# Will this change to a Trainium2 kernel pass its check?

The kernel runs 3 model parts in a row (falcon, hunyuan, whisper) on the 8 cores of one Trainium2 chip. It is written with Tile and Bass and kept as a source tree under src/, which a build step joins into one file. The check builds it, runs it in the instruction-level simulator with the race detector on, and compares the outputs with a reference. The source before the change passes.

## The change

~~~diff
--- a/src/hunyuan/ffn.py
+++ b/src/hunyuan/ffn.py
@@ -96,7 +96,7 @@
             if tt == 0:
                 k.outg[tt].share(k.exchange, o[:], "sent")
             else:
-                k.outg[tt].to_rank0(k.exchange, o[:], own=True, group="down")
+                k.outg[tt].to_rank0(k.exchange, o[:], own=True, group="rows")
     def settle(self):
         self.k.exchange.settle("down")
     def store(self, *tts):
--- a/src/schedule.py
+++ b/src/schedule.py
@@ -23,7 +23,7 @@
     down = Down(h)
     hunyuan.ffn_up(h, down, turn, load_next=lambda: load_whisper(w), load_between=lambda ap: load_k(w, ap))
     tiles = [*hunyuan.down_tiles(h), *whisper.receive_tiles(w)]
-    program.exchange.open(Block(tiles, 11 + 20))
+    program.exchange.open(Block(tiles, 11 + 21))
     whisper.take_rows(w, h.outg[0])
     whisper.start(w)
     whisper.to_x1(w, down)
--- a/src/whisper/loads.py
+++ b/src/whisper/loads.py
@@ -56,9 +56,9 @@
 def up_weights(k):
     landed(k)
     k.w_up = weight(k, "w_up", UP, 2, frame="up")
-    loads = k.w_up.loads()
-    return [loads[n : n + 2] for n in range(0, len(loads), 2)]
-def down_weights(k):
+    return [k.w_up.loads()[0:2], k.w_up.loads()[2:3]]
+def last_weights(k):
     k.w_down = weight(k, "w_down", D, 1, NM, frame="down")
-    return [[load] for load in k.w_down.loads()]
+    down = k.w_down.loads()
+    return [k.w_up.loads()[3:], down[0:2], down[2:3], down[3:4], down[4:5]]
 
--- a/src/whisper/plan.py
+++ b/src/whisper/plan.py
@@ -8,7 +8,7 @@
     co_projection, cross_mix, cross_norm, cross_out, cross_q, cross_q_tiles, cross_qc_tile, cross_scores,
     cross_exp, cross_max, cross_spread, cross_transpose, fold_cq, gather_cmix, spread_cq, swap_cq,
 )
-from src.whisper.loads import down_weights, late_weights, load_rest, up_weights
+from src.whisper.loads import last_weights, late_weights, load_rest, up_weights
 from src.whisper.mlp import exchange_partials, final_residual, gather_output, mlp, reduce_columns, up_bias
 from src.whisper.project import o_projection, residual, residual_columns
 from src.whisper.self_attn import (
@@ -94,32 +94,32 @@
     self_mix_transpose(k, (2,))
     self_mix(k, (2,))
     gather_mixC(k)
+    k.bg.loads += up_weights(k)
     k.res1 = residual(k, k.xb, 4, 0, "res1")
-    run("K10 K11 K20 K21")
+    half, total, rows = down.steps(2)
+    run("K10")
+    half()
+    run("K11 K20")
+    total()
+    run("K21")
+    rows()
     run("M0 norms")
     o_projection(k, lambda: run("T30 T31"), lambda: run("T40 K30"), lambda: run("K31"))
 def to_cross_mix(k, down):
     bg, run = k.bg, k.bg.run
+    down.settle()
     down.send(4)
-    bg.loads += up_weights(k)
-    steps = down.steps(2)
+    bg.loads += last_weights(k)
     run("T41")
     fold_cq(k)
     run("M2 K40")
     swap_k(k, 0, 4)
     run("K41")
     spread_cq(k)
-    steps.pop(0)()
-    run("T50 T51")
-    steps.pop(0)()
-    run("v_bias K50 K51")
-    steps.pop(0)()
-    down.deliver(2)
-    run("M4")
+    run("T50 T51 v_bias K50 K51 M4")
     bg.settle()
     swap_k(k, 4, 6)
-    down.settle()
-    bg.loads += down_weights(k)
+    down.deliver(2)
     cross_q(k, lambda: run("V00"))
     run("V01 V10")
     swap_cq(k)
~~~

## Review

The diff moves the to_rank0 deliveries of the Down tiles other than tile 0 from group "down" to group "rows" in src/hunyuan/ffn.py and runs the steps of tile 2 earlier in src/whisper/plan.py. This look at src/hunyuan/ffn.py around the hunk asks what steps(2), settle, send and deliver do, and which groups and tiles they name.

~~~text
$ cat -n src/hunyuan/ffn.py | sed -n '40,119p'
40	            meanwhile[kt]()
41	    for ht in range(HT):
42	        up_finish(k, ups[ht], 0, ht)
43	@scoped
44	def up_second(k, ht):
45	    up = k.bank("up", [128, 8, HALF], F32)
46	    up_matmul(k, up, 1, ht)
47	    up_finish(k, up, 1, ht)
48	class Down:
49	    def __init__(self, k):
50	        self.k, self.parts, self.rows = k, {}, {}
51	        self.ran = lambda last: None
52	        self.units = {f"D{tt}{c}": (lambda tt=tt, c=c: self.chunk(tt, c)) for tt in range(NT) for c in range(3)}
53	    def chunk(self, tt, c):
54	        k, nc = self.k, self.k.nc
55	        if c == 0:
56	            key, plus = (("part", 0), ("part", 2816), ("part", 5632), ("recv", 0), ("recv0", 0), ("recv0", 0))[tt]
57	            self.parts[tt] = k.at(key, [128, D], BF, "part", plus=plus)
58	        part, cols = self.parts[tt], slice(512 * c, min(512 * c + 512, D))
59	        d = k.bank("dn", [128, 512], F32)[:, 0:cols.stop - cols.start]
60	        self.ran(k.wdn.moving(nc, d, lambda ht: k.hid[tt // 3][:, tt % 3, ht, :], cols))
61	        return lambda: copy(nc, ACT, part[:, cols], d)
62	    def send(self, tt):
63	        k, how = self.k, dict(rearrange="R p (S n) -> S p R n", sizes={"n": SL})
64	        with k.nc.named_scope(f"down_send{tt}"):
65	            k.exchange.broadcast(k.recv[tt][:], self.parts[tt][:], "down" if tt else "sent", **how)
66	    def tile(self, tt):
67	        with self.k.nc.named_scope(f"down_tile{tt}"):
68	            for c in range(3):
69	                self.chunk(tt, c)()
70	        self.send(tt)
71	    def finish(self, tt):
72	        for step in self.steps(tt):
73	            step()
74	        self.deliver(tt)
75	    def steps(self, tt):
76	        k, nc = self.k, self.k.nc
77	        r, cell = k.recv[tt], {}
78	        def half():
79	            cell["t4"] = k.t4.next()
80	            nc.vector.tensor_tensor(cell["t4"][:], r[:, 0:4, :], r[:, 4:8, :], ALU.add)
81	            if tt:
82	                hold(nc.sync, r[:])
83	        def total():
84	            t4 = cell["t4"]
85	            nc.vector.tensor_tensor(t4[:, 0:2, :], t4[:, 0:2, :], t4[:, 2:4, :], ALU.add)
86	            nc.vector.tensor_tensor(t4[:, 0, :], t4[:, 0, :], t4[:, 1, :], ALU.add)
87	        def rows():
88	            t4, o = cell["t4"], k.o.next()
89	            self.rows[tt] = o
90	            nc.vector.tensor_tensor(t4[:, 1, :], t4[:, 0, :], k.gsl[:], ALU.mult)
91	            nc.vector.tensor_tensor(o[:], t4[:, 1, :], k.x2tok[:, tt, :], ALU.add)
92	        return [under(nc, f"down_finish{tt}", step) for step in (half, total, rows)]
93	    def deliver(self, tt):
94	        k, o = self.k, self.rows[tt]
95	        with k.nc.named_scope(f"down_deliver{tt}"):
96	            if tt == 0:
97	                k.outg[tt].share(k.exchange, o[:], "sent")
98	            else:
99	                k.outg[tt].to_rank0(k.exchange, o[:], own=True, group="down")
100	    def settle(self):
101	        self.k.exchange.settle("down")
102	    def store(self, *tts):
103	        k = self.k
104	        with k.nc.named_scope("down_store"):
105	            for _, rank in arms(k.tc, ENG.SP):
106	                if rank == 0:
107	                    for tt in tts:
108	                        k.outg[tt].store(k.nc.sync, k.out[block(tt), :])
~~~

src/hunyuan/ffn.py showed that, for tt above 0, send broadcasts into k.recv on group "down", half reads k.recv[tt] and calls hold on it with nc.sync, and deliver calls k.outg[tt].to_rank0 with k.exchange. This look, from the exchange that lines 65 and 99 name, asks how src/common/exchange.py counts a group.

~~~text
$ cat -n src/common/exchange.py | sed -n '1,80p'
1	from concourse import bass
2	from contextlib import ExitStack
3	from typing import NamedTuple, Sequence
4	from src.common.base import CHIP, NC
5	from src.common.topology import address_of, arms, mask_of, reaching
6	class Block(NamedTuple):
7	    tiles: list
8	    slots: int
9	class Move(NamedTuple):
10	    lanes: Sequence
11	    pieces: list
12	    @staticmethod
13	    def of(lanes, src, to):
14	        return Move(lanes, [(src, to)])
15	def arrivals(plan, rank):
16	    moves = [move for sender in range(NC) for move in plan(sender)]
17	    return sum(len(m.lanes) for m in moves if any(to == rank for _, dsts in m.pieces for to, _ in dsts))
18	class Group:
19	    def __init__(self, slot):
20	        self.slot, self.due, self.sources = slot, dict.fromkeys(range(NC), 0), {r: [] for r in range(NC)}
21	    def sent(self, rank, count, aps):
22	        self.due[rank] += count
23	        self.sources[rank] += aps
24	class Exchange:
25	    def __init__(self, tc, stack):
26	        self.tc, self.nc = tc, tc.nc
27	        self.cc = self.block = None
28	        stack.push(self._leave)
29	    def _leave(self, failed, *_):
30	        if failed is None:
31	            self.close()
32	    def open(self, block):
33	        self.close()
34	        self.block = ExitStack()
35	        opened = self.tc.collective(replica_groups=CHIP, sems=block.slots, shared_outs=[t[:] for t in block.tiles])
36	        self.cc = self.block.enter_context(opened)
37	        self.slots, self.groups = list(self.cc.sems), {}
38	    def close(self):
39	        if self.block is not None:
40	            for name in self.groups:
41	                self.settle(name)
42	            self.block.close()
43	        self.block = None
44	    def slot(self):
45	        return self.slots.pop(0)
46	    def _group(self, name):
47	        if name is None:
48	            return None, {}
49	        if name not in self.groups:
50	            self.groups[name] = Group(self.slot())
51	        return self.groups[name], dict(local_sem=self.groups[name].slot)
52	    def broadcast(self, out, src, group=None, alone=False, **pattern):
53	        slot = self.slot()
54	        group, local = self._group(group)
55	        count = self.cc.remote_dma_broadcast_einops(out, src, remote_sem=slot, **pattern, **local)
56	        for rank in range(NC) if group else ():
57	            group.sent(rank, self.nc.gpsimd.remote_dma_broadcast_local_sem_inc, [src])
58	        self.cc.wait_inc(slot, count, acquire=[out], block_collective=alone)
59	    def send(self, slot, plan, group=None, then=None, engines=()):
60	        group, local = self._group(group)
61	        seen = set()
62	        for arm, rank in arms(self.tc, *engines):
63	            taken, moves, sources = 0, [], []
64	            for lanes, pieces in plan(rank):
65	                mask = mask_of(lanes)
66	                assert not mask & taken, (rank, lanes)
67	                taken |= mask
68	                aimed = []
69	                for src, dsts in pieces:
70	                    to = [(dst, address_of(arm, core, lanes)) for core, dst in dsts]
71	                    aimed.append(([src], [bass.Dst(dst, rid=pa.rid, pnc=pa.pnc, write_sem=slot.sem) for dst, pa in to]))
72	                    sources.append(src)
73	                if len(aimed) == 1:
74	                    moves.append(bass.RemoteDMATransfer(dma_engine_mask=mask, srcs=aimed[0][0], dsts=aimed[0][1]))
75	                else:
76	                    how = dict(pieces=aimed, alu_op=bass.HOSTGEN_ALU_COPY)
77	                    moves.append(bass.RemoteDMATransfer(dma_engine_mask=mask, **how))
78	            if moves:
79	                self.cc.remote_dma_fused(moves, **local)
80	            if rank not in seen and group:
~~~

Lines 46-51 and 52-58 of src/common/exchange.py showed one slot taken per new group name and one per broadcast, with the broadcast source counted on the group. The rest of the file, where send goes on and settle lies, is read to learn what a settle waits for.

~~~text
$ cat -n src/common/exchange.py | sed -n '80,150p'
80	            if rank not in seen and group:
81	                group.sent(rank, bin(taken).count("1"), sources)
82	            seen.add(rank)
83	            if then:
84	                then(rank)
85	    def deliver(self, plan, group, aps):
86	        slot, due = self.slot(), [arrivals(plan, rank) for rank in range(NC)]
87	        assert len(set(due)) == 1, due
88	        self.send(slot, plan, group)
89	        self.arrived(slot, due[0], aps)
90	    def pair(self, moves, group):
91	        by_parity = [moves(0), moves(1)]
92	        share = 16 // len(by_parity[0])
93	        def plan(rank):
94	            return [
95	                Move(range(n * share, (n + 1) * share), [(src, [(rank ^ flip, dst)]) for dst, src in pieces])
96	                for n, (flip, pieces) in enumerate(by_parity[rank % 2])
97	            ]
98	        self.deliver(plan, group, [dst for parity in by_parity for _, pieces in parity for dst, _ in pieces])
99	    def to_rank0(self, place, src, lanes=reaching, group=None, own=False, then=None, engines=()):
100	        slot = self.slot()
101	        senders = range(0 if own else 1, NC)
102	        def plan(rank):
103	            return [Move.of(lanes(rank, 0), src, [(0, place(rank))])] if rank in senders else []
104	        def arrived(rank):
105	            if rank == 0:
106	                self.arrived(slot, arrivals(plan, 0), [place(r) for r in senders])
107	                if then:
108	                    then()
109	        self.send(slot, plan, group, arrived, engines)
110	    def arrived(self, slot, count, aps):
111	        self.cc.wait_inc(slot, count, acquire=aps)
112	    def settle(self, name):
113	        group = self.groups[name]
114	        due, group.due = group.due, dict.fromkeys(range(NC), 0)
115	        if not any(due.values()):
116	            return
117	        sources, group.sources = group.sources, {r: [] for r in range(NC)}
118	        if len(set(due.values())) == 1:
119	            every = []
120	            for ap in (ap for r in range(NC) for ap in sources[r]):
121	                if not any(ap is one for one in every):
122	                    every.append(ap)
123	            self._settled(group, due[0], every)
124	            return
125	        for _, rank in arms(self.tc):
126	            if due[rank]:
127	                self._settled(group, due[rank], sources[rank])
128	    def _settled(self, group, count, aps):
129	        self.cc.wait_inc(group.slot, count, acquire_for_writing=aps, block_collective=True)
~~~

The diff moves the calls of down.steps(2), down.settle and down.deliver(2) within src/whisper/plan.py, around down.send(4). This look at the plan around those hunks asks in which order the sends, the receives and the background runs stand before the change.

~~~text
$ cat -n src/whisper/plan.py | sed -n '50,129p'
50	    down.ran = lambda last: setattr(k, "last", last)
51	    run, warm = k.bg.run, lambda n, bank=4: keep_warm(k, n, bank)
52	    down.tile(1)
53	    k.lnA, out = feature_columns(k, k.rowsA, "lnA", "lnA", F32)
54	    out()
55	    qkv_bias(k)
56	    hold(k.nc.sync, k.x)
57	    load_rest(k)
58	    more_constants(k)
59	    ln1_normalize(k)
60	    run("D20 D21 D22")
61	    ln1_transpose(k)
62	    out = residual_columns(k)
63	    project_qkv(k, 0)
64	    project_qkv(k, 1)
65	    out()
66	    evacuate_qk(k)
67	    k.bg.settle()
68	    swap_c(k)
69	    down.send(2)
70	    project_qkv(k, 2)
71	    k.bg.loads += late_weights(k)
72	    self_transposes(k)
73	    run("D30")
74	    self_scores(k, 0)
75	    self_scores(k, 1)
76	    evacuate_v(k)
77	    run("D31 D32")
78	    self_softmax(k, 0)
79	    self_softmax(k, 1)
80	    k.bg.settle()
81	    down.send(3)
82	    self_mix_transpose(k, (0, 1))
83	    self_mix(k, (0, 1))
84	    gather_mixO(k)
85	    row_tables(k)
86	    late_constants(k)
87	    down.finish(1)
88	    run("D40 D41")
89	    self_transposes_c(k)
90	    run("D42")
91	    self_scores(k, 2)
92	    run("k_bias own K00 K01")
93	    self_softmax(k, 2)
94	    self_mix_transpose(k, (2,))
95	    self_mix(k, (2,))
96	    gather_mixC(k)
97	    k.res1 = residual(k, k.xb, 4, 0, "res1")
98	    run("K10 K11 K20 K21")
99	    run("M0 norms")
100	    o_projection(k, lambda: run("T30 T31"), lambda: run("T40 K30"), lambda: run("K31"))
101	def to_cross_mix(k, down):
102	    bg, run = k.bg, k.bg.run
103	    down.send(4)
104	    bg.loads += up_weights(k)
105	    steps = down.steps(2)
106	    run("T41")
107	    fold_cq(k)
108	    run("M2 K40")
109	    swap_k(k, 0, 4)
110	    run("K41")
111	    spread_cq(k)
112	    steps.pop(0)()
113	    run("T50 T51")
114	    steps.pop(0)()
115	    run("v_bias K50 K51")
116	    steps.pop(0)()
117	    down.deliver(2)
118	    run("M4")
119	    bg.settle()
120	    swap_k(k, 4, 6)
121	    down.settle()
122	    bg.loads += down_weights(k)
123	    cross_q(k, lambda: run("V00"))
124	    run("V01 V10")
125	    swap_cq(k)
126	    cross_q_tiles(k)
127	    bg.settle()
128	    k.kv = "kv_late"
129	    k.res2 = residual(k, k.x1f, 5, 2, "res2", more=6)
~~~

Lines 112-129 of exchange.py showed that settle waits for the group's whole due count, with sources acquired for writing. Plan lines 103 and 121 showed send(4) standing before that settle; the change reverses them, so its source and the weight loads come into question. Which settle, send and finish follow in src/whisper/plan.py from line 129 on?

~~~text
$ cat -n src/whisper/plan.py | sed -n '129,200p'
129	    k.res2 = residual(k, k.x1f, 5, 2, "res2", more=6)
130	    def value(f, load=True, swap=1):
131	        run(" ".join(unit for unit in ("V%d0" % f, "V%d1" % f) if unit in bg.units), load=load)
132	        bg.settle()
133	        if swap:
134	            swap_v(k, f + 1 - swap, f + 1)
135	    value(0, swap=0)
136	    value(1, swap=2)
137	    value(2)
138	    run("V30")
139	    cross_scores(k, 0)
140	    cross_max(k, 0)
141	    value(3)
142	    cross_qc_tile(k)
143	    cross_exp(k, 0)
144	    cross_scores(k, 1)
145	    cross_max(k, 1)
146	    cross_exp(k, 1)
147	    k.nc.scalar.preload_act_table_set("gelu_apprx_tanh_and_others")
148	    value(4, load=False)
149	    cross_transpose(k, 0, 0)
150	    cross_transpose(k, 0, 1)
151	    cross_norm(k, 0)
152	    value(5, load=False)
153	    cross_transpose(k, 1, 0)
154	    cross_transpose(k, 1, 1)
155	    cross_norm(k, 1)
156	    cross_mix(k, [(0, f) for f in range(6)] + [(1, f) for f in range(5)])
157	    cross_spread(k)
158	    cross_mix(k, [(1, 5)], last=True)
159	    cross_out(k)
160	    gather_cmix(k)
161	def to_output(k, down):
162	    run = k.bg.run
163	    for step in (*down.steps(3), *down.steps(4)):
164	        step()
165	    run("D50 D51")
166	    k.bg.settle()
167	    keep_warm(k, 4, 6)
168	    co_projection(k, lambda: keep_warm(k, 3, 3), lambda: keep_warm(k, 2, 3))
169	    hold(k.nc.sync, k.X2[:])
170	    down.store(0, 1, 2)
171	    final_residual(k)
172	    up_bias(k)
173	    run("D52")
174	    k.bg.settle()
175	    down.send(5)
176	    down.deliver(3)
177	    down.deliver(4)
178	    down.store(3, 4)
179	    keep_warm(k, 5, 6)
180	    mlp(k)
181	    exchange_partials(k)
182	    down.finish(5)
183	    down.store(5)
184	    k.exchange.settle("local")
185	    keep_warm(k, 9, 5)
186	    reduce_columns(k)
187	    gather_output(k)
~~~

The hunk of src/whisper/loads.py regroups w_up and w_down loads, but prints neither the body of landed nor the places of the frames. This look at that file asks where the weights are placed and what they wait for.

~~~text
$ cat -n src/whisper/loads.py | sed -n '1,64p'
1	from src.common.base import BF, NC
2	from src.common.ordering import hold
3	from src.common.stream import Load
4	from src.common.vectors import rows_load, side_by_side
5	from src.common.weights import Weight, rows_along
6	from src.whisper.config import CW, D, NF, NK, NM, UP
7	from src.whisper.frames import AHEAD, load_frames
8	def weight(k, name, cols, per=None, n=NK, **how):
9	    return Weight(k, name, rows_along(k.ins[name][:, :], n), n, cols, per, **how)
10	def load_first(k):
11	    ins, early = k.ins, "early"
12	    k.w_qkv = [weight(k, "w_" + n, CW, frame=early) for n in "qkv"]
13	    k.w_ck = weight(k, "w_ck", 320, 5, frame=early)
14	    k.mem = {f: k.ahead(f"mem{f}", [128, D], BF) for f in range(AHEAD, NF)}
15	    k.w_cv = weight(k, "w_cv", 320, 5, frame=early)
16	    k.w_oO = k.ahead("w_oO", [128, NC, CW], BF)
17	    k.w_oC = k.ahead("w_oC", [128, 2, CW], BF)
18	    k.w_cq = weight(k, "w_cq", CW, frame=early)
19	    wo = ins["w_o"][:, :].rearrange("(i r) c -> r i c", r=320)
20	    mid = ins["w_o"][:, :].rearrange("(i r) c -> i r c", r=320)[:, 128:192].rearrange("i (s q) c -> i s (q c)", q=2)
21	    w_o = [Load(k.w_oO, [(k.w_oO[:, 0::2], wo[0:128]), (k.w_oO[:, 1::2], wo[192:320])])]
22	    w_o += [Load(k.w_oC, [(k.w_oC[:].rearrange("p q c -> p (q c)"), mid)])]
23	    w_qkv = [w.load(0) for w in k.w_qkv]
24	    k.rest = [w_o, [*load_frames(k, range(AHEAD, NF)), *k.w_cq.loads()]]
25	    k.first += [load.tile[:] for load in [*w_qkv, *k.w_ck.loads(), *w_o, *k.rest[1], *k.w_cv.loads()]]
26	    k.stream.section("whisper", [vectors(k), w_qkv])
27	def load_k(k, ap):
28	    k.stream.after_arrival("w_ck", k.w_ck.loads(), ap)
29	def load_rest(k):
30	    k.stream.section("whisper_rest", k.rest)
31	def vectors(k):
32	    rows = [
33	        ("rowsA", D, ("g_a", "b_a")), ("rowsB", D, ("g_c", "b_c", "g_m", "b_m")),
34	        ("rowsO", CW, ("b_o", "b_co", "b_down")), ("b_ck", 320, ("b_ck",)), ("b_cv", 320, ("b_cv",)),
35	        ("b_cq", CW, ("b_cq",)), ("b_up", UP, ("b_up",)),
36	    ]
37	    loads = []
38	    for name, width, inputs in rows:
39	        tile = k.ahead(name, [len(inputs), width], BF)
40	        setattr(k, name, tile)
41	        loads.append(rows_load(k, tile, inputs))
42	    k.b_qkv = k.ahead("b_qkv", [1, 3 * CW], BF)
43	    return loads + [side_by_side(k, k.b_qkv, ("b_q", "b_k", "b_v"), CW)]
44	def landed(k):
45	    for ap in k.first:
46	        hold(k.nc.sync, ap)
47	    k.first = []
48	def late_weights(k):
49	    k.w_coO = k.at("w_coO", [128, NC, CW], BF)
50	    k.w_coC = k.at("w_coC", [128, 4, CW], BF)
51	    k.nc.gpsimd.memset(k.w_coC[0:64], 0.0)
52	    wco = k.ins["w_co"][:, :].rearrange("(i r) c -> r i c", r=320)
53	    co = [Load(k.w_coO, [(k.w_coO[:, 0::2], wco[0:128])]), Load(k.w_coO, [(k.w_coO[:, 1::2], wco[192:320])])]
54	    co += [Load(k.w_coC, [(k.w_coC[64:128], wco[128:192])])]
55	    return [co, *([load] for load in k.w_cv.loads())]
56	def up_weights(k):
57	    landed(k)
58	    k.w_up = weight(k, "w_up", UP, 2, frame="up")
59	    loads = k.w_up.loads()
60	    return [loads[n : n + 2] for n in range(0, len(loads), 2)]
61	def down_weights(k):
62	    k.w_down = weight(k, "w_down", D, 1, NM, frame="down")
63	    return [[load] for load in k.w_down.loads()]
~~~

The weights of the loads.py hunk name frames "up" and "down", and ffn.py line 56 names "part", "recv" and "recv0". This grep over src asks where those keys get their offsets and who else lies on them.

~~~text
$ grep -rnE '"recv0?"|"part"|"up"|"down"|"w_up"|"w_down"|\bt4\b ?=|k\.o ?=|"rows"|"o"' src
src/hunyuan/config.py:19:        "w_up": cols, "b_up": vec, "w_down": rows,
src/hunyuan/plan.py:54:    k.recv = [k.at("recv0", [128, 8, SL], BF)]
src/hunyuan/plan.py:69:    k.wup = Weight(k, "w_up", rows_apart(k.ins["w_up"]), KT, HID, 3)
src/hunyuan/plan.py:102:    k.wdn = Weight(k, "w_down", rows_apart(k.ins["w_down"]), HT, D, 2)
src/hunyuan/plan.py:103:    k.stream.after_arrival("w_down", k.wdn.loads(), k.rall[:])
src/hunyuan/plan.py:119:    k.recv += [k.at("recv", [128, 8, SL], BF, plus=2816 * i) for i in range(1, NT)]
src/hunyuan/ffn.py:10:    k.t4 = k.ring("t4", [128, 4, SL], F32, 2)
src/hunyuan/ffn.py:11:    k.o = k.ring("o", [128, SL], BF, NT)
src/hunyuan/ffn.py:35:    ups = [k.bank("up", [128, 8, HALF], F32) for ht in range(HT)]
src/hunyuan/ffn.py:45:    up = k.bank("up", [128, 8, HALF], F32)
src/hunyuan/ffn.py:56:            key, plus = (("part", 0), ("part", 2816), ("part", 5632), ("recv", 0), ("recv0", 0), ("recv0", 0))[tt]
src/hunyuan/ffn.py:57:            self.parts[tt] = k.at(key, [128, D], BF, "part", plus=plus)
src/hunyuan/ffn.py:65:            k.exchange.broadcast(k.recv[tt][:], self.parts[tt][:], "down" if tt else "sent", **how)
src/hunyuan/ffn.py:84:            t4 = cell["t4"]
src/hunyuan/ffn.py:99:                k.outg[tt].to_rank0(k.exchange, o[:], own=True, group="down")
src/hunyuan/ffn.py:101:        self.k.exchange.settle("down")
src/whisper/config.py:15:    for n in ("w_q", "w_k", "w_v", "w_o", "w_cq", "w_co", "w_up"):
src/whisper/config.py:23:    spec["w_down"] = (EVERY, None)
src/whisper/mlp.py:10:    k.ups = [k.bank("up", [128, 2, T + 2], F32) for m in range(NM)]
src/whisper/mlp.py:88:    k.drain.run("down", [k.hid, k.w_down.chunks[-1][0]], last)
src/whisper/loads.py:58:    k.w_up = weight(k, "w_up", UP, 2, frame="up")
src/whisper/loads.py:62:    k.w_down = weight(k, "w_down", D, 1, NM, frame="down")
src/common/layout.py:40:    t4=R4, o=R4 + 5632, xb=R4 + 7168, u3=R4 + 17856, recv0=R1 + 25344, outg0=R1 + 28160, recv=R2, outg=R2 + 16896,
src/common/layout.py:97:    ffn = _of(HUNYUAN, w_up=16896, part=8448, w_down=16896, hid=9216, t4=6336, xb=2112, u3=4608,
src/common/layout.py:100:    down = _of(HUNYUAN, part=8448, w_down=16896, hid=9216, t4=5632, o=2112, recv0=5632, recv=16896, x2tok=2112)
src/common/layout.py:105:    late += _of(HUNYUAN, w_down=16896, t4=7744, recv0=5632)
src/falcon/down.py:14:        return rows_apart(k.ins["w_down"][t * P : (t + n) * P, cols])
src/falcon/down.py:24:    acc = Later(lambda: k.acc(bank, (P, DC), name="down"))
src/falcon/down.py:42:    acc = Later(lambda: k.acc(bank, (P, DC), name="down"))
src/falcon/down.py:43:    part = k.at("part", [P, DC], BF, f"part{s}_{i}", plus=(3 * s + i - 1) * DC * 2)
src/falcon/config.py:19:        "w_up": (None, DIE), "b_up": (DIE,),
src/falcon/config.py:20:        "w_down": (DIE, None), "b_down": (DIE,),
src/falcon/plan.py:52:    k.recv = [k.at("recv", [P, 3, DC], BF, f"recv{s}", plus=s * 3 * KB) for s in range(NS)]
src/falcon/up.py:12:        return rows_apart(k.ins["w_up"][rows, q * 512 : (q + 1) * 512])
src/falcon/up.py:24:        acc = Later(lambda: k.acc("acc", (P, 4, P), name="up"))
src/falcon/oproj.py:46:    acc = Later(lambda: k.acc(where, (P, DC), name="o"))
~~~

ffn.py line 56 and src/hunyuan/plan.py line 54 put parts[4], parts[5] and recv[0] on recv0; layout.py line 40 places it at R1+25344. Loads.py showed landed called before w_up is placed in frame "up". Hazards: D50 over the unsettled source of send(4), and earlier weight loads over old tiles. Which offsets does layout.py give?

~~~text
$ cat -n src/common/layout.py | sed -n '20,99p'
20	FALCON_KEPT = [(189 * KB, SHARED[0])]
21	FALCON_BANKS = dict(acc=(0, 1), s0=(2,), s1=(3,), st=(4,), pv=(6, 7))
22	R4 = 0
23	R0 = R4 + 24640
24	R5 = R0 + 32768
25	E1 = R5 + 13824
26	R2 = E1 + 21440
27	R1 = R2 + 34144
28	R3 = R1 + 30976
29	E2 = R3 + 16896
30	E3 = E2 + 23904
31	HUNYUAN = dict(
32	    wmodA=156 * KB, wmodB=167 * KB, cond=180 * KB, silt=180 * KB + 352, sil=180 * KB + 384, part66=180 * KB + 416,
33	    mods=R2, bm01r=R2 + 11264, wqkv=R2 + 16896, bqkvr=R2 + 28512, hrows=R2 + 29920,
34	    bqkv=R2 - 1056, sq=R2 - 1568, ss=R2 - 1184, hT=R2, zn=R2 + 30048, z=R3 + 5632,
35	    w_o=R1, w_cq=R0, w_co=R2, qT=R4, kT=R4 + 3072, V=R4 + 6144, pt=R4 + 8288, mix=R4 + 22112,
36	    memx=R3, wckv=R5 + 8192,
37	    p=R4, cpt=R4 + 4096, mix2=R4 + 7168, mix2T=R4 + 9984, q2=R4 + 12096, x2b=R4 + 13632, csq=R4 + 15744,
38	    qc=R5, cT=R5 + 3072, x2rows=R5 + 5184, rall=R5 + 8000, x2tok=R5 + 11072, cAll=R3,
39	    w_up=R1, part=R1 + 16896, w_down=R0, hid=R0 + 22528,
40	    t4=R4, o=R4 + 5632, xb=R4 + 7168, u3=R4 + 17856, recv0=R1 + 25344, outg0=R1 + 28160, recv=R2, outg=R2 + 16896,
41	)
42	EARLY = [(E1, R2 - 1568), (E2, E3)]
43	HUNYUAN_KEPT = [(E3, SHARED[0])]
44	HUNYUAN_BANKS = dict(
45	    condT=(5,), modps=(6, 7), b01ps=(5,), bqkvps=(6,), turnh=(4,),
46	    tp=(4, 5, 6, 7),
47	    e=(0, 2),
48	    xot=(4, 5), mxt=(3, 7), acc=(0, 1, 2, 4, 5, 6),
49	    cacc=(0, 1), cs=(3, 4, 7, 3, 0, 1, 4, 7), css=(2,), ctp=(5,), cpv=(6,), m2t=(2,), coacc=(0, 1, 7),
50	    mean=(3,), var=(4,), gps=(6,), bps=(5,), xps=(6, 7),
51	    up=(0, 1, 2, 3, 4, 5), dn=(6, 7, 6, 0, 1, 2) + (0, 1) * 4 + (0, 1, 3, 5),
52	)
53	WHISPER = dict(
54	    mem0=R1 + 16896, mem1=R1 + 19456, mem2=R1 + 22016,
55	    memT=R1, w_coO=R0 + 22528, w_coC=R0 + 25088,
56	    P0=E1 + 17280, P1=E2,
57	)
58	WHISPER_EARLY = [(E1, R2), (E2, E3), (R4 + 9280, R4 + 17856)]
59	WHISPER_UP = [(E1 + 7680, E1 + 17280), (E2 + 17280, E2 + 19840), (E2 + 3200, E2 + 5760)]
60	WHISPER_DOWN = [(R2, R2 + 7680), (E2 + 5760, E2 + 10880)]
61	WHISPER_BESIDE = [(R3, E2), (R1 + 7680, R1 + 16896), (R5, R5 + 11072), (R4 + 17856, R0), (R0 + 31744, R5),
62	                  (R0 + 16896, R0 + 22528), (R2 + 16896, R2 + 19712)]
63	WHISPER_BEHIND = [(R1 + 16896, R1 + 25344)]
64	WHISPER_TAIL = [(R1, R1 + 7680)]
65	WHISPER_KEPT = WHISPER_BESIDE + WHISPER_BEHIND + WHISPER_TAIL
66	WHISPER_BANKS = dict(
67	    lnA=(5,), hT=(7, 5), b_qkv=(2,), xres=(3,), qk=(6,), v=(7,),
68	    qkT=(5,), qkcT=(7,), s=(6, 5, 7), sPT=(6,), smix=(5,),
69	    ahead=(2, 0, 1), memT=(0, 1), kv=(2, 3, 4), kv_late=(6, 7),
70	    x=(5, 6), gram=(7,),
71	    cqrows=(0,), cqgb=(5,), cq=(7,), cqT=(7,), cqcT=(5,),
72	    cs=(0, 3), PT=(0, 1, 3, 4), norm=(0,), co=(2,), coc=(5,),
73	    upgb=(4,), x2t=(7,), up=(0, 1, 2, 3, 4), dn=(7, 5, 0), ln3=(6,), red=(4,),
74	)
75	def _apart(what, spans):
76	    spans = sorted(spans)
77	    for (_, end), (start, _) in zip(spans, spans[1:]):
78	        assert end <= start, (what, end, start)
79	def _of(places, **sizes):
80	    return [(places[key], places[key] + size) for key, size in sizes.items()]
81	def check():
82	    for kept in (FALCON_KEPT, HUNYUAN_KEPT + EARLY, WHISPER_KEPT + WHISPER_EARLY, WHISPER_UP + WHISPER_DOWN):
83	        _apart("spans of a layer", kept + [SHARED])
84	    down = _of(FALCON, w_up0=32 * KB, outbuf=32 * KB, h2=12 * KB, own=3 * KB, x2=8 * KB, w_down1=32 * KB,
85	               recv=24 * KB, rest=8 * KB)
86	    first = _of(HUNYUAN, bm01r=5632, wqkv=11616, bqkvr=1056, hrows=192, bqkv=1056, sq=384, ss=128)
87	    _apart("hunyuan's first weights beside falcon's down phase", down + FALCON_KEPT + first + _of(HUNYUAN, part66=288, mods=2112))
88	    mods = _of(HUNYUAN, wmodA=11264, wmodB=11264, cond=352, silt=32, sil=32, part66=288)
89	    up = _of(FALCON, w_down1=16 * KB, w_down2=16 * KB, rest=8 * KB)
90	    _apart("hunyuan's modulation beside falcon's up phase", up + FALCON_KEPT + mods)
91	    x = [(FALCON["outbuf"], FALCON["outbuf"] + 24 * KB)]
92	    x.append((FALCON["outbuf"] + 24 * KB, FALCON["outbuf"] + 32 * KB))
93	    norm = _of(HUNYUAN, hT=16896, zn=4096, z=4224, memx=4096, w_o=30976, wckv=5632, qT=8288)
94	    first = [span for span in first if span[1] <= R2 + 29920]
95	    first = [span for span in first if span[0] >= R2 + 16896 or span[1] <= R2]
96	    _apart("hunyuan's x beside its first stages", x + norm + first + EARLY + HUNYUAN_KEPT)
97	    ffn = _of(HUNYUAN, w_up=16896, part=8448, w_down=16896, hid=9216, t4=6336, xb=2112, u3=4608,
98	              recv=33792, cAll=16896, rall=3072, x2tok=2112)
99	    _apart("whisper's first weights beside hunyuan's ffn", ffn + HUNYUAN_KEPT + WHISPER_EARLY)
~~~

Also open is whether an exchange block closes, and so settles its groups (exchange.py lines 38-43), between send(4) and D50. Does src/schedule.py, where the diff opens Block(tiles, 11 + 21), open or close another block there?

~~~text
$ cat -n src/schedule.py | sed -n '1,60p'
1	from src.common.exchange import Block
2	from src.falcon import plan as falcon
3	from src.falcon.context import Falcon
4	from src.falcon.down import gather_last, put_last
5	from src.hunyuan import plan as hunyuan
6	from src.hunyuan.ahead import plan_ahead, plan_mods, receive
7	from src.hunyuan.context import Hunyuan
8	from src.hunyuan.ffn import Down
9	from src.whisper import plan as whisper
10	from src.whisper.context import Whisper
11	from src.whisper.frames import AHEAD, load_ahead, turn_ahead
12	from src.whisper.loads import load_first as load_whisper, load_k
13	def run(program):
14	    f, h, w = Falcon(program), Hunyuan(program), Whisper(program)
15	    falcon.up_to_gelu(f, lambda free: plan_mods(h, f, free))
16	    def ahead(*args):
17	        hunyuan.take_rows(h, f.outbuf, f.out)
18	        return plan_ahead(h, *args, lambda: put_last(f), lambda: gather_last(f), lambda: falcon.store_last(f))
19	    falcon.down_and_out(f, lambda: receive(h), lambda: hunyuan.plan_first(h), ahead)
20	    hunyuan.to_x1(h)
21	    hunyuan.to_x2(h, lambda: load_ahead(w))
22	    turn = lambda: [turn_ahead(w, f) for f in range(AHEAD)]
23	    down = Down(h)
24	    hunyuan.ffn_up(h, down, turn, load_next=lambda: load_whisper(w), load_between=lambda ap: load_k(w, ap))
25	    tiles = [*hunyuan.down_tiles(h), *whisper.receive_tiles(w)]
26	    program.exchange.open(Block(tiles, 11 + 20))
27	    whisper.take_rows(w, h.outg[0])
28	    whisper.start(w)
29	    whisper.to_x1(w, down)
30	    whisper.to_cross_mix(w, down)
31	    whisper.to_output(w, down)
~~~

layout.py put recv0 at R1+25344, and ffn.py line 56 puts parts[4] and parts[5] both there at plus 0; schedule.py lines 26-31 open no other block after send(4). Still open are whether D50 may overwrite the source before it is read, and the weight loads on frame "up". Who settles in src, and who issues bg.loads?

~~~text
$ grep -rnE 'settle\(|\.loads\b|def ahead|WHISPER_UP|WHISPER_EARLY|load=|"early"|outg\[|\.broadcast\(|"sent"' src
src/hunyuan/cross.py:34:    k.memT = k.keep("memT", [128, 8, M_TXT], BF, "early")
src/hunyuan/cross.py:35:    k.kz, k.kn = ([k.keep(f"{name}{i}", [128, 2, E], dtype, "early") for i in range(2)] for name, dtype in (("kz", F32), ("kn", BF)))
src/hunyuan/cross.py:36:    k.kc = k.keep("kc", [128, 2, M_TXT], BF, "early")
src/hunyuan/cross.py:37:    k.vc = k.keep("vc", [128, 2, 2, E + 1], BF, "early")
src/hunyuan/cross.py:41:    k.exchange.broadcast(k.Kall[0:E], k.kc[0:E], "sent", repeat="R p h k -> S p R h k")
src/hunyuan/cross.py:42:    k.exchange.broadcast(k.Vall[:], k.vc[:], "sent", repeat="R p t h e -> S p R t h e")
src/hunyuan/norm2.py:55:    k.exchange.broadcast(k.x2tok[:], k.x2rows[:], "sent", rearrange="R (t j) (S n) -> S (R j) t n", sizes={"j": 16, "n": SL})
src/hunyuan/plan.py:23:    loads = k.wcq[1].loads()
src/hunyuan/plan.py:28:    k.stream.section("w_co", [k.wco.loads()])
src/hunyuan/plan.py:34:    k.x1T = k.keep("x1T", [128, KT, OWN], F32, "early")
src/hunyuan/plan.py:35:    k.x1b = k.keep("x1b", [128, KT, OWN], BF, "early")
src/hunyuan/plan.py:36:    k.mixT = k.keep("mixT", [128, KT, OWN], BF, "early")
src/hunyuan/plan.py:37:    k.u = k.ring("u", [128, 4, HALF], F32, 4, "early")
src/hunyuan/plan.py:56:    k.exchange.open(Block([*k.cAll, k.rall, k.x2tok, k.recv[0], k.outg[0]], 8))
src/hunyuan/plan.py:71:    k.stream.plain(*k.wup.loads())
src/hunyuan/plan.py:98:        k.exchange.broadcast(k.cAll[0][:, :, k0:k1, :], k.cT[:, 0, k0:k1, :], "sent", repeat="R p m t -> S p R m t")
src/hunyuan/plan.py:100:    k.exchange.broadcast(k.rall[:], k.rstd[:], "sent", repeat="R p t -> S p R t")
src/hunyuan/plan.py:101:    k.exchange.broadcast(k.cAll[1][:], k.cT[:, 1, :, :], "sent", repeat="R p m t -> S p R m t")
src/hunyuan/plan.py:103:    k.stream.after_arrival("w_down", k.wdn.loads(), k.rall[:])
src/hunyuan/plan.py:121:    return [*k.recv[1:], *k.outg[1:]]
src/hunyuan/attention.py:89:            gather = lambda hf=hf: k.exchange.broadcast(
src/hunyuan/attention.py:90:                k.mixg[hf][:], unit(2 * hf)["mix"][:], "sent", alone=hf == 1,
src/hunyuan/ffn.py:65:            k.exchange.broadcast(k.recv[tt][:], self.parts[tt][:], "down" if tt else "sent", **how)
src/hunyuan/ffn.py:97:                k.outg[tt].share(k.exchange, o[:], "sent")
src/hunyuan/ffn.py:99:                k.outg[tt].to_rank0(k.exchange, o[:], own=True, group="down")
src/hunyuan/ffn.py:100:    def settle(self):
src/hunyuan/ffn.py:101:        self.k.exchange.settle("down")
src/hunyuan/ffn.py:108:                        k.outg[tt].store(k.nc.sync, k.out[block(tt), :])
src/hunyuan/ahead.py:65:    gather = lambda: k.exchange.broadcast(k.mods[:], k.part[:], "all", repeat="R p t -> S p R t")
src/hunyuan/ahead.py:89:    settled = f.settle("settle_parts", "all", f.copied[3, 3], 9.0, 8.5)
src/hunyuan/ahead.py:103:    k.Kall = k.keep("Kall", [128, 8, 2, M_TXT], BF, "early")
src/hunyuan/ahead.py:104:    k.Vall = k.keep("Vall", [128, 8, 2, 2, E + 1], BF, "early")
src/hunyuan/ahead.py:105:    k.mixg = [k.keep(f"mixg{hf}", [HALF, 8, SL], BF, "early") for hf in range(2)]
src/hunyuan/ahead.py:136:        k.stream.section("w_o", [k.wo.loads()])
src/hunyuan/ahead.py:139:        k.stream.section("w_cq", [k.wcq[0].loads()])
src/hunyuan/oproj.py:17:    k.xown = k.keep("xown", [OWN, D], BF, "early")
src/whisper/cross_attn.py:163:    k.exchange.broadcast(k.CO[:], k.cmix[:], "local", repeat="R p t -> S p R t")
src/whisper/mlp.py:92:    k.exchange.broadcast(k.Y3[:], src, "local", rearrange="R (S s) f -> S (R s) f", sizes=dict(s=16))
src/whisper/project.py:85:    k.exchange.broadcast(ST[: 4 * NC], rows[:], "local", repeat="R q t -> S (R q) t")
src/whisper/project.py:87:    k.exchange.broadcast(
(95 lines in all)
~~~

The list was cut at 40 of 95 lines, so it did not show the issuer of bg.loads or all settles. The changed order leaves parts[4] unsettled until the block closes, while parts[5] takes recv0. Where does the library name acquire_for_writing?

~~~text
$ grep -rnE 'acquire_for_writing|unsettled|pending_src|in.flight|block_collective' lib/concourse
(library or docs, not printed)
~~~

ffn.py line 57 allocates through k.at: what frees an old tile when another takes its bytes?

~~~text
$ grep -rnE 'def (at|keep|ahead|ring|next|place|_place|free|hold|loads|load|run|settle|slot)\b|release|overlap|overlay|tile_pool|\.tile\(|alloc|self\.live|loads\.pop|min_join|reuse' src/common
src/common/evacuate.py:29:            self.sems[engine] = self.tc.alloc_semaphore("drain_" + engine)
src/common/evacuate.py:31:    def run(self, name, reads, parts):
src/common/arena.py:14:        return self.sbuf.tile(list(shape), dtype, name=self._name(name), offset=offset)
src/common/arena.py:16:        return self.psum.tile(list(shape), dtype, name=self._name(name), offset=BANK * bank)
src/common/arena.py:27:        return self.arena.tile(name, shape, dtype, self.take(bytes_of(shape, dtype)))
src/common/arena.py:33:    def next(self):
src/common/arena.py:37:        return self.arena.tile(self.name, self.shape, self.dtype, self.offset + k * bytes_of(self.shape, self.dtype))
src/common/arena.py:41:    def next(self):
src/common/arena.py:50:    def at(self, key, shape, dtype, name=None, plus=0):
src/common/arena.py:51:        return self.arena.tile(name or key, shape, dtype, self.places[key] + plus)
src/common/arena.py:52:    def keep(self, name, shape, dtype, frame=None):
src/common/arena.py:53:        return self.frame(frame).tile(name, shape, dtype)
src/common/arena.py:56:    def ring(self, key, shape, dtype, n=1, frame=None):
src/common/stream.py:13:        self.ring = [tc.alloc_semaphore(f"stream{i}") for i in range(RING)]
src/common/constants.py:7:        self.ident = self.frame.tile("ident", [P, P], BF)
src/common/constants.py:16:            self.tiles[name] = self.frame.tile(name, shape, dtype)
src/common/vectors.py:15:    def load(self):
src/common/weights.py:12:        def place(t0, m):
src/common/weights.py:24:    def load(self, i, queue=None, cols=None):
src/common/weights.py:29:    def loads(self, split=1):
src/common/exchange.py:44:    def slot(self):
src/common/exchange.py:112:    def settle(self, name):
src/common/context.py:30:    def keep(self, name, shape, dtype=F32, frame=None):
src/common/context.py:32:    def ring(self, key, shape, dtype, n=1, frame=None):
src/common/context.py:36:    def next(self, key, shape, dtype, n):
src/common/topology.py:35:    regs = {name: nc.alloc_register(engine=kind, name="core_" + name) for name in values}
src/common/planner.py:49:    def load(self, name, mbytes, emit, deps=(), prio=0, pace=None):
src/common/planner.py:53:    def settle(self, name, group, sent, us, prio):
src/common/planner.py:80:    def run(self):
src/common/planner.py:122:    def run(self, names, load=True):
src/common/planner.py:130:                self.stream.behind(self.loads.pop(0), self.mark())
src/common/planner.py:131:    def settle(self):
src/common/ordering.py:7:def hold(engine, ap):
src/common/ordering.py:10:    def run():
src/common/ordering.py:15:    def run(k, *args, **kw):
~~~

The grep showed that arena.py lines 14 and 51 make a tile at a fixed offset, but printed no code that frees the old one. Weighed with exchange.py lines 38-43 and 112-129, does the late settle of parts[4] stop the build, or do the bytes of recv0 go unguarded?

## Verdict

1. The change puts down.settle() before down.send(4) in src/whisper/plan.py, moves steps(2) and the weight loads earlier, and gives the row deliveries of the Down tiles other than tile 0 group "rows", with one more slot.
2. exchange.py lines 46-58 take one slot for a new group, which fits 11 + 21 if the old count was exact.
3. parts[4] and parts[5] both lie at recv0 with plus 0 (ffn.py line 56, layout.py line 40). Before, plan.py line 121 settled "down" after send(4) at line 103, so the wait of exchange.py lines 128-129 acquired parts[4] for writing before D50 at line 165 took these bytes.
4. Now that settle covers the earlier sends of group "down". The source of parts[4] stays in the group, and schedule.py lines 26-31 open no other block. The next settle of "down" is likely the one in close (exchange.py lines 38-43), after D50 to D52 and send(5).
5. That last wait is likely an access to parts[4], which it names for writing. parts[5] needs the slot before the wait, and the wait comes after send(5), which reads parts[5]. The slot and the wait likely wait on each other. A data race on recv0 is the lesser possibility, because the code that frees a slot was not read.
6. Still open: the places that w_up and w_down take beside the early tiles, and the issue of bg.loads. They weigh less than step 5.

Forecast: deadlock.

## The check

~~~text
tile_stack_falcon_hunyuan_whisper.py: 52 modules, 3746 lines
E   concourse.bass_interp.DeadlockException: Deadlock detected!
E   Tile part_923_19548 (needed by I-19564, InstTensorCopy from src/common/evacuate.py:4) is waiting for a slot of tag 'offset=152160 bytes=2816 bufs=1 align_bytes=32' of pool 'arena' (bufs=1); all of that tag's slots are held by part_816_16387.
E   Tile warm_931_19608 (needed by I-19609, InstMatmult from src/common/tensor.py:16) is waiting for a slot of tag 'offset=6144 bytes=2048 bufs=1 align_bytes=32' of pool 'banks' (bufs=1); all of that tag's slots are held by dn_925_19557.
E   If the tiles on a line above must be live at the same time, raise bufs= for their tag or give some of them another tag.
E   If tiles on the same bytes must be live at the same time, give one of them other bytes, for example with offset= or a larger ring window.
Core 0 deadlocked waiting for tile slot part_923_19548 (space=SB, bytes=360448, tag=Some("offset=152160 bytes=2816 bufs=1 align_bytes=32_arena_95")) in I-19564
Core 0 deadlocked waiting for tile slot warm_931_19608 (space=PSUM, bytes=262144, tag=Some("offset=6144 bytes=2048 bufs=1 align_bytes=32_banks_98")) in I-19609
(cores stuck: [0]; every core's waits and its program are in check.log)
1 failed
~~~

## Finding the cause

The build answered that the slot at offset 152160, which is recv0, is held by part_816 while part_923 waits for it. The code of planner.py lines 122-131 pops bg.loads. Does bg.settle interact with the regrouped weight loads?

~~~text
$ cat -n src/common/planner.py | sed -n '98,145p'
98	            cost, emit = o.ways[eng]
99	            o.engine, o.end = eng, start + cost
100	            self.clock[eng] = o.end
101	            self.log.append((start, o.end, eng, o.name))
102	            o.last = emit()
103	            if o.pace:
104	                wait_for(self.tc, o.last, o.pace.last, "pacing")
105	            for opener, tag in o.closes:
106	                assert (opener, tag) in held, f"planner: {o.name} closes {opener.name}, which holds no bank"
107	                self.slots[tag][held.pop((opener, tag))] = o.end + SEM_US
108	            for u in users.get(o, ()):
109	                waits[u] -= 1
110	                if not waits[u]:
111	                    del waits[u]
112	                    avail.append(u)
113	        assert not waits, "planner: unreachable ops, such as " + next(iter(waits)).name
114	def in_order(words, jobs):
115	    for word in words.split():
116	        jobs[word[0]](*map(int, word[1:]))
117	class Background:
118	    def __init__(self, stream, units, clash, mark):
119	        self.stream, self.units, self.clash, self.mark = stream, units, clash, mark
120	        self.evacuate, self.pending = None, ""
121	        self.loads = []
122	    def run(self, names, load=True):
123	        for name in names.split():
124	            assert not self.clash(self.pending, name), (self.pending, name)
125	            with self.stream.nc.named_scope("bg_" + name):
126	                after = self.units.pop(name)()
127	            self.settle()
128	            self.evacuate, self.pending = after, name
129	            if self.loads and load:
130	                self.stream.behind(self.loads.pop(0), self.mark())
131	    def settle(self):
132	        if self.evacuate:
133	            self.evacuate()
134	        self.evacuate, self.pending = None, ""
~~~

The patch will go where the old settle stood. Which lines does the changed to_cross_mix in src/whisper/plan.py now hold from the end of the first stage to swap_cq?

~~~text
$ cat -n src/whisper/plan.py | sed -n '84,130p'
84	    gather_mixO(k)
85	    row_tables(k)
86	    late_constants(k)
87	    down.finish(1)
88	    run("D40 D41")
89	    self_transposes_c(k)
90	    run("D42")
91	    self_scores(k, 2)
92	    run("k_bias own K00 K01")
93	    self_softmax(k, 2)
94	    self_mix_transpose(k, (2,))
95	    self_mix(k, (2,))
96	    gather_mixC(k)
97	    k.bg.loads += up_weights(k)
98	    k.res1 = residual(k, k.xb, 4, 0, "res1")
99	    half, total, rows = down.steps(2)
100	    run("K10")
101	    half()
102	    run("K11 K20")
103	    total()
104	    run("K21")
105	    rows()
106	    run("M0 norms")
107	    o_projection(k, lambda: run("T30 T31"), lambda: run("T40 K30"), lambda: run("K31"))
108	def to_cross_mix(k, down):
109	    bg, run = k.bg, k.bg.run
110	    down.settle()
111	    down.send(4)
112	    bg.loads += last_weights(k)
113	    run("T41")
114	    fold_cq(k)
115	    run("M2 K40")
116	    swap_k(k, 0, 4)
117	    run("K41")
118	    spread_cq(k)
119	    run("T50 T51 v_bias K50 K51 M4")
120	    bg.settle()
121	    swap_k(k, 4, 6)
122	    down.deliver(2)
123	    cross_q(k, lambda: run("V00"))
124	    run("V01 V10")
125	    swap_cq(k)
126	    cross_q_tiles(k)
127	    bg.settle()
128	    k.kv = "kv_late"
129	    k.res2 = residual(k, k.x1f, 5, 2, "res2", more=6)
130	    def value(f, load=True, swap=1):
~~~

The message names part_816 as the holder and part_923 as the waiter. Does check.log print the last access to part_816?

~~~text
$ grep -rnE 'part_816|part_923|wait_inc|settle|release' check.log
1959:Core 0, ins I-21475, BassTilePoolBoundary (release boundary of pool banks) from src/main.py:11 deadlocked waiting for instruction I-20507, InstTensorScalarPtr from src/whisper/mlp.py:39 to complete in instruction I-21475
1960:Core 0, ins I-21475, BassTilePoolBoundary (release boundary of pool banks) from src/main.py:11 deadlocked waiting for instruction I-20434, InstMatmult from src/common/tensor.py:7 to complete in instruction I-21475
1961:Core 0, ins I-21475, BassTilePoolBoundary (release boundary of pool banks) from src/main.py:11 deadlocked waiting for instruction I-20415, InstMatmult from src/common/tensor.py:16 to complete in instruction I-21475
1962:Core 0, ins I-21475, BassTilePoolBoundary (release boundary of pool banks) from src/main.py:11 deadlocked waiting for instruction I-19761, InstTensorCopy from src/common/evacuate.py:4 to complete in instruction I-21475
1963:Core 0, ins I-21475, BassTilePoolBoundary (release boundary of pool banks) from src/main.py:11 deadlocked waiting for instruction I-20542, InstMatmult from src/common/tensor.py:7 to complete in instruction I-21475
1964:Core 0, ins I-21475, BassTilePoolBoundary (release boundary of pool banks) from src/main.py:11 deadlocked waiting for instruction I-20469, InstTensorScalarPtr from src/whisper/mlp.py:39 to complete in instruction I-21475
1965:Core 0, ins I-21475, BassTilePoolBoundary (release boundary of pool banks) from src/main.py:11 deadlocked waiting for instruction I-20923, InstMatmult from src/common/tensor.py:16 to complete in instruction I-21475
1966:Core 0, ins I-21475, BassTilePoolBoundary (release boundary of pool banks) from src/main.py:11 deadlocked waiting for instruction I-19615, InstMatmult from src/common/tensor.py:7 to complete in instruction I-21475
1967:Core 0, ins I-21475, BassTilePoolBoundary (release boundary of pool banks) from src/main.py:11 deadlocked waiting for instruction I-20523, InstMatmult from src/common/tensor.py:7 to complete in instruction I-21475
1968:Core 0, ins I-21475, BassTilePoolBoundary (release boundary of pool banks) from src/main.py:11 deadlocked waiting for instruction I-20450, InstMatmult from src/common/tensor.py:7 to complete in instruction I-21475
1969:Core 0, ins I-21475, BassTilePoolBoundary (release boundary of pool banks) from src/main.py:11 deadlocked waiting for instruction I-20431, InstMatmult from src/common/tensor.py:7 to complete in instruction I-21475
1970:Core 0, ins I-21475, BassTilePoolBoundary (release boundary of pool banks) from src/main.py:11 deadlocked waiting for instruction I-20485, InstMatmult from src/common/tensor.py:7 to complete in instruction I-21475
1971:Core 0, ins I-21475, BassTilePoolBoundary (release boundary of pool banks) from src/main.py:11 deadlocked waiting for instruction I-19631, InstTensorCopy from src/common/evacuate.py:4 to complete in instruction I-21475
[cut]
~~~

Planner.py lines 122-134 showed that bg.settle runs the pending evacuate and leaves bg.loads alone. The check.log rows printed did not show the last access to part_816. Does a second settle of "down" at the old place, after send(4), free recv0 before D50?

The message names part_923, first written by the copy I-19564, as waiting for the slot at offset 152160, held by part_816. The offset is R1 + 25344 = 126816 + 25344, the place of recv0 in layout.py line 40, and ffn.py line 56 puts parts[4] and parts[5] there. The change set down.settle() before down.send(4) at plan.py lines 110-111 and removed the settle after it. The source of send(4) therefore stayed in group "down" until a settle that likely comes at close of the block (exchange.py lines 38-43). That wait likely uses parts[4] after D50 asks for its slot and after send(5) reads parts[5], so neither could go first.

~~~diff
--- a/src/whisper/plan.py
+++ b/src/whisper/plan.py
@@ -119,6 +119,7 @@
     run("T50 T51 v_bias K50 K51 M4")
     bg.settle()
     swap_k(k, 4, 6)
+    down.settle()
     down.deliver(2)
     cross_q(k, lambda: run("V00"))
     run("V01 V10")
~~~

The scheduler likely orders the kernel now: the second settle acquires parts[4] before D50 takes recv0, and the check likely passes. The regrouped weight loads remain the least read part.

~~~text
tile_stack_falcon_hunyuan_whisper.py: 52 modules, 3747 lines
Relative error of output 0 in the simulator: 4.741e-03
Relative error of output 1 in the simulator: 5.486e-03
Relative error of output 2 in the simulator: 7.074e-03
1 passed
~~~

## Why

The change moves down.settle() ahead of down.send(4) in src/whisper/plan.py and leaves no settle of group "down" between that send and D50. By src/hunyuan/ffn.py line 56, parts[4], the source of send(4), and parts[5], of which D50 is the first chunk, share recv0. The build stopped with part_923 waiting for the slot at offset 152160, held by part_816. A second down.settle() before down.deliver(2), with the rest of the change kept, made the check pass, which bears out the missing settle. The printed lines do not show which later access kept part_816 alive; the settle in close (src/common/exchange.py lines 38-43) is the likely one. The kernel passed where group "down" was settled between send(4) and D50, and failed at the build where it was not.

Read before the verdict: src/hunyuan/ffn.py:40-119, src/common/exchange.py:1-80, src/common/exchange.py:80-150, src/whisper/plan.py:50-129, src/whisper/plan.py:129-200, src/whisper/loads.py:1-64, src/common/layout.py:20-99, src/schedule.py:1-60.
